# Will this change to a Trainium2 kernel pass its check?

The kernel runs 3 model parts in a row (dino, conformer, roberta) on the 8 cores of one Trainium2 chip. It is written with Tile and Bass and kept as a source tree under src/, which a build step joins into one file. The check builds it, runs it in the instruction-level simulator with the race detector on, and compares the outputs with a reference. The source before the change passes.

## The change

~~~diff
--- a/src/conformer/mlp.py
+++ b/src/conformer/mlp.py
@@ -78,12 +78,13 @@
     def part(self, j, lo, n):
         half, at = divmod(lo, 512)
         return self.c.part[j][:, half, at : at + n]
-    def down_own(self):
+    def down_own(self, others):
         c, nc = self.c, self.nc
         for i, ((lo, n), acc) in enumerate(zip(COLS, self.own_accs())):
             if i >= len(self.begun):
                 self.down_matmuls(acc, 0, lo, n, last=False)
-            add_rows(nc, acc, c.consts.ident[:], self.part(1, lo, n), last=True)
+            for j in (*others[i], 1):
+                add_rows(nc, acc, c.consts.ident[:], self.part(j, lo, n), last=j == 1)
             x, pre = c.x[:, lo : lo + n], c.pre[:, lo : lo + n]
             nc.vector.scalar_tensor_tensor(x, acc, 0.5, pre, op0=ALU.mult, op1=ALU.add)
             self.moments.count(x)
--- a/src/conformer/mlp_2.py
+++ b/src/conformer/mlp_2.py
@@ -1,7 +1,7 @@
 from src.common.names import ACTF, ALU, F32, P
 from src.common.turns import of_tile
-from src.conformer.config import OUT_GROUPS, SHARED_TURN
-from src.conformer.mlp import Mlp
+from src.conformer.config import D, OUT_GROUPS, SHARED_TURN
+from src.conformer.mlp import COLS, Mlp
 from src.conformer.norm import keep_warm, turn_of
 from src.conformer.traffic import hand_over, share_tokens
 def mlp_2(c, next_x, beside):
@@ -19,11 +19,11 @@
         mlp.up_slots_alone((1, 2, 3))
         c.f2up.end()
         mlp.down_others("sent")
-        for j in (2, 3):
-            part = c.part[j][:].rearrange("p a b -> p (a b)")
-            nc.vector.scalar_tensor_tensor(c.pre[:], part, 0.5, c.pre[:], op0=ALU.mult, op1=ALU.add)
+        for j, n in ((2, D), (3, COLS[0][1])):
+            part = c.part[j][:].rearrange("p a b -> p (a b)")[:, 0:n]
+            nc.vector.scalar_tensor_tensor(c.pre[:, 0:n], part, 0.5, c.pre[:, 0:n], op0=ALU.mult, op1=ALU.add)
         c.prog.preload(ACTF.Sqrt)
-        mlp.down_own()
+        mlp.down_own(((), (3,), (3,)))
         c.f2down.end()
         keep_warm(c, 2, mlp.moments.counts)
         c.stream.hold(final_rows(c, mlp.moments, next_x))
--- a/src/dino/down.py
+++ b/src/dino/down.py
@@ -50,6 +50,7 @@
                 ready.append(i)
                 beside(i)
         ps.end()
+        k.exchange.sent("pair_sent", [k.h2all[:, 0:G], k.hid[:], k.x2[:]], block=True)
         next_here = ahead()
         leave(ready.pop(0))
     send_home(k, next_here)
--- a/src/dino/traffic.py
+++ b/src/dino/traffic.py
@@ -3,9 +3,9 @@
 from src.common.names import CORES, DIE, P
 from src.dino.config import G, KH, KN, NC, NEXT_D, NEXT_T, T, TG, output_tile
 from src.dino.plan import FPC, NFC, OUT_CHUNKS
-ATTENTION = (*(f"h{c}" for c in range(NC)), "gotA", "gotB")
+ATTENTION = (*(f"h{c}" for c in range(NC)), "pair_sent", "gotA", "gotB")
 MLP = (
-    "ln2_0", "ln2_1", *(f"hid{c}" for c in range(NFC)), "x2", "rows", HOME_SENT,
+    "ln2_0", "ln2_1", *(f"hid{c}" for c in range(NFC)), "x2", "pair_sent", "rows", HOME_SENT,
     *sorted({f"next{m0}" for m0, _, _ in OUT_CHUNKS if m0 < KN}),
 )
 def open_attention(k):
@@ -14,8 +14,9 @@
     k.home.land_in_dram()
     k.exchange.open([k.h2all[:], k.hid_got[:], k.x2h[:], k.home.landed, *(x[:] for x in next_x)], MLP)
 def to_pair(k, sem, *copies):
-    k.exchange.go(Transfer.across(sem, 1, *copies))
+    k.exchange.go(Transfer.across(sem, 1, *copies, sent="pair_sent"))
 def exchange_heads(k):
+    k.exchange.sent("pair_sent", [h[:] for h in k.h_own], block=True)
     pattern = "R p (S t) -> S p R t"
     k.exchange.all_to_all("gotA", k.gotA[:], k.mixA[:], pattern)
     k.exchange.all_to_all("gotB", k.gotB[0 : P // 2], k.mixB[:], pattern)
--- a/src/roberta/stages.py
+++ b/src/roberta/stages.py
@@ -54,7 +54,7 @@
     steps.ffn.up(1, range(0, 1))
     steps.ffn.up_pipeline(1, range(1, 15))
     steps.ffn.up(1, range(15, 16))
-    steps("exp_ln dnB0 dnB1 dnB2 dnB3 fuB0 dnB20 dnB21 dnB22 dnB23 fuB2 dnB30 dnB31 dnB32 dnB33 fuB3 faB0 faB2 faB3")
+    steps("exp_ln dnB0 dnB1 dnB2 dnB3 fuB0 dnB20 dnB21 dnB22 dnB23 faB0 fuB2 dnB30 dnB31 dnB32 dnB33 fuB3 faB2 faB3")
     steps("fgB@x")
     steps.norm(1, 1).finish_half()
 def layers(k, before, backlog):
~~~

## Review

Nothing has been printed beyond the change itself. It touches the residual sums of the conformer MLP, the pair semaphores of dino, and the step order of roberta. What does down_own read and write in src/conformer/mlp.py, and which accumulators and parts does it use?

~~~text
$ cat -n src/conformer/mlp.py | sed -n '1,80p'
1	from src.common.matmul import Columns, accumulate, activate, add_rows, bank_slices
2	from src.common.names import ACTF, ALU, BF16, P
3	from src.common.order import Done, HandOff, fill_and_empty
4	from src.conformer.config import NT, QT, SLOTS
5	from src.conformer.norm import moments
6	from src.conformer.traffic import send_part
7	COLS = ((0, 512), (512, 320), (832, 192))
8	class Mlp:
9	    def __init__(self, c, name, up, down, bias):
10	        self.c, self.nc, self.name, self.up, self.down, self.bias, self.h = c, c.nc, name, up, down, bias, c.h
11	        self.hid = [c.ph.tile([P, QT, P], BF16, f"{name}_hid{j}") for j in range(SLOTS)]
12	        self.begun = []
13	    def hidden(self, j, banks, per=4):
14	        w_of, h_of = (lambda k, m: self.up(k, m * P, P)), (lambda k: self.h[j][:, k, :])
15	        return Columns(self.nc, bank_slices(banks, P, per), per, w_of, h_of, NT)
16	    def up_begin(self, j):
17	        return self.hidden(j, [self.c.acc2(f"{self.name}_up{j}")])
18	    def up_slot(self, j, between):
19	        sums = self.hidden(j, [self.c.acc(f"{self.name}_up{j}{half}") for half in range(2)])
20	        sums.whole(*range(0, 4))
21	        between()
22	        sums.whole(*range(4, 8))
23	        self.silu(j, sums)
24	    def silu(self, j, sums, tiles=range(QT)):
25	        pairs = [(m, (self.hid[j][:, m, :], sums.dst[m])) for m in tiles]
26	        return activate(self.nc, ACTF.Silu, pairs, lambda m: self.c.vec(self.bias, m))
27	    def up_slots_alone(self, slots):
28	        c = self.c
29	        accs = [c.acc2(f"{self.name}_up{j}") for j in slots[:2]]
30	        def group(j, sums, m):
31	            tiles = range(m, m + 4)
32	            return (lambda: sums.whole(*tiles)), (lambda: self.silu(j, sums, tiles)), [self.hid[j]] if m else []
33	        groups = [group(j, sums, m) for j, sums in self.hidden_of(slots, accs) for m in (0, 4)]
34	        read = [*self.up.tiles(), *(self.h[j] for j in slots)]
35	        fill_and_empty(c, f"{self.name}_up", groups, 4, read, [*accs, c.vec.block_of(self.bias).cols])
36	    def hidden_of(self, slots, accs):
37	        return [(j, self.hidden(j, [accs[i % 2]])) for i, j in enumerate(slots)]
38	    def down_matmuls(self, out, j, lo, n, **ends):
39	        hid_of, w_of = (lambda k: self.hid[j][:, k, :]), (lambda k: self.down(k, lo, n))
40	        return accumulate(self.nc, out, hid_of, w_of, range(QT), **ends)
41	    def down_others(self, sent, beside=None):
42	        c, nc = self.c, self.nc
43	        order = (2, 3, 1)
44	        parts = {j: [c.ph.tile([P, 512], BF16, f"{self.name}_part{j}{half}") for half in range(2)] for j in order}
45	        pair, both = [c.acc(f"{self.name}_dn0{half}") for half in range(2)], c.acc2(f"{self.name}_dn1")
46	        accs = [[t[:] for t in pair], [both[:, 0:512], both[:, 512:1024]]]
47	        pe, *others = runners = c.counters.runners("pe", "dve", "act")
48	        hands, copies, done = [HandOff(pe, e) for e in others], (nc.vector.tensor_copy, nc.scalar.copy), Done()
49	        with c.tc.tile_critical(name=f"{self.name}_down", done=done) as section:
50	            for i, j in enumerate(order):
51	                for half, (hand, copy) in enumerate(zip(hands, copies)):
52	                    acc, part = accs[i % 2][half], parts[j][half]
53	                    hand.run(lambda: self.down_matmuls(acc, j, half * 512, 512), lambda: copy(part[:], acc), ahead=2)
54	                    done.at(hand.emptied[-1], part)
55	                    if beside and not half and i < 2:
56	                        beside()
57	            for half, hand in enumerate(hands):
58	                done.at(hand.filled[-1], *self.down.tiles(), *(self.hid[j] for j in order))
59	                done.at(hand.emptied[-1], pair[half], both)
60	            if beside:
61	                done.at(hands[0].emptied[-1], c.diag, c.consts.ident, c.vec.block_of("taps").cols)
62	            done.end(*runners)
63	        for j in order:
64	            for half in range(2):
65	                send_part(c, self.name, j, half, parts[j][half][:], sent)
66	        self.parts = [t[:] for pair in parts.values() for t in pair]
67	        return section
68	    def own_begin(self):
69	        lo, n = COLS[0]
70	        self.begun = [self.own_acc(0)]
71	        self.down_matmuls(self.begun[0], 0, lo, n, last=False)
72	    def own_acc(self, i):
73	        return self.c.acc(f"{self.name}_own{i}")[:, 0 : COLS[i][1]]
74	    def own_accs(self):
75	        self.moments = moments(self.c, len(COLS))
76	        for i in range(len(COLS)):
77	            yield self.begun[i] if i < len(self.begun) else self.own_acc(i)
78	    def part(self, j, lo, n):
79	        half, at = divmod(lo, 512)
80	        return self.c.part[j][:, half, at : at + n]
~~~

The change adds a pair_sent semaphore to dino. How do open_attention, open_mlp, to_pair and exchange_heads use the exchange in src/dino/traffic.py?

~~~text
$ cat -n src/dino/traffic.py | sed -n '1,80p'
1	from src.common.exchange import HALF, Transfer, crosses
2	from src.common.home import HOME_SENT
3	from src.common.names import CORES, DIE, P
4	from src.dino.config import G, KH, KN, NC, NEXT_D, NEXT_T, T, TG, output_tile
5	from src.dino.plan import FPC, NFC, OUT_CHUNKS
6	ATTENTION = (*(f"h{c}" for c in range(NC)), "gotA", "gotB")
7	MLP = (
8	    "ln2_0", "ln2_1", *(f"hid{c}" for c in range(NFC)), "x2", "rows", HOME_SENT,
9	    *sorted({f"next{m0}" for m0, _, _ in OUT_CHUNKS if m0 < KN}),
10	)
11	def open_attention(k):
12	    k.exchange.open([k.h[:], k.gotA[:], k.gotB[:]], ATTENTION)
13	def open_mlp(k, next_x):
14	    k.home.land_in_dram()
15	    k.exchange.open([k.h2all[:], k.hid_got[:], k.x2h[:], k.home.landed, *(x[:] for x in next_x)], MLP)
16	def to_pair(k, sem, *copies):
17	    k.exchange.go(Transfer.across(sem, 1, *copies))
18	def exchange_heads(k):
19	    pattern = "R p (S t) -> S p R t"
20	    k.exchange.all_to_all("gotA", k.gotA[:], k.mixA[:], pattern)
21	    k.exchange.all_to_all("gotB", k.gotB[0 : P // 2], k.mixB[:], pattern)
22	    return k.nc.vector.tensor_copy(k.gotB[P // 2 : P, 0::2, :], k.gotB[0 : P // 2, 1::2, :])
23	def send_hidden(k, c):
24	    f = slice(c * FPC, (c + 1) * FPC)
25	    to_pair(k, f"hid{c}", *((k.hid_got[:, 1 - side, f, :], k.hid[:, side, f, :]) for side in range(2)))
26	def output_runs(side):
27	    return (0, KN, KN * side), (KN, KH - KN, 2 * KN + (KH - KN) * side)
28	def send_residual(k):
29	    def run(i):
30	        m, n, _ = output_runs(0)[i]
31	        first = lambda rank: output_runs(1 - rank % 2)[i][2]
32	        return k.x2h[:, 1, m : m + n], lambda rank: k.x2[:, first(rank) : first(rank) + n, :]
33	    to_pair(k, "x2", run(0), run(1))
34	def first_run(rank, part):
35	    return 8 * (rank % 2 ^ part) + G * (rank // 2)
36	def late_stores(k, next_x, backlog):
37	    rows = DIE * P
38	    for j, x in enumerate(next_x):
39	        backlog.add(k.home, lambda t, j=j: t[j * P : (j + 1) * P, 0:NEXT_D], x[:])
40	    landed = [lambda t: t[0:rows, NEXT_D:], *(lambda t, lo=lo: t[lo : lo + P, :] for lo in range(rows, T, P))]
41	    for view in landed:
42	        backlog.add(k.home, view, view(k.home.landed))
43	def place(c, landed, rank):
44	    m0, n, part = OUT_CHUNKS[c]
45	    first, col = first_run(rank, part), output_tile(m0, rank % 2)
46	    runs = landed.rearrange("(s p) n -> p s n", p=TG)
47	    return runs[:, first : first + G, col * P : (col + n) * P]
48	def pieces(rank, part):
49	    found = []
50	    for g in range(G):
51	        first = TG * (first_run(rank, part) + g)
52	        for tile in range(NEXT_T // P):
53	            lo, hi = max(first, P * tile), min(first + TG, P * (tile + 1))
54	            if lo < hi:
55	                found.append((tile, lo - P * tile, g, lo - first, hi - lo))
56	    return found
57	def hand_over(k, c, next_x):
58	    m0, n, part = OUT_CHUNKS[c]
59	    if m0 >= KN:
60	        return
61	    cols = lambda side: slice(output_tile(m0, side) * P, (output_tile(m0, side) + n) * P)
62	    def sends(rank):
63	        copies = []
64	        for i, (tile, row, g, at, size) in enumerate(sorted(pieces(rank, part), key=lambda piece: -piece[-1])):
65	            for j in range(DIE):
66	                core = tile // DIE * DIE + (rank + i + j) % DIE
67	                to, src = next_x[core ^ tile], k.rows[c][at : at + size, g, :]
68	                copies.append((core, to[row : row + size, cols(rank % 2)], src))
69	        return sorted(copies, key=lambda copy: not crosses(rank, copy[0]))
70	    acquire = [x[:, cols(side)] for x in next_x for side in range(2)]
71	    k.exchange.go_in_parts(Transfer(f"next{m0}", sends, acquire, engines=HALF // 2, sent=HOME_SENT), part == 1)
72	def send_home(k, behind):
73	    def copies(rank):
74	        for c, (m0, _, part) in enumerate(OUT_CHUNKS):
75	            to, src = place(c, k.home.landed, rank), k.rows[c][:]
76	            skip = DIE * P - TG * first_run(rank, part) if m0 < KN else 0
77	            if skip <= 0:
78	                yield to, src
79	            elif skip < G * TG:
80	                g, skip = divmod(skip, TG)
~~~

The change adds a wait after ps.end in src/dino/down.py. What stands before and after it, and which copies to the pair does this file start?

~~~text
$ cat -n src/dino/down.py | sed -n '1,80p'
1	from src.common.matmul import accumulate, copy, turn_tiles
2	from src.common.names import ALU, BF16, F32, P
3	from src.dino.config import FT, G, KN, TG, TL
4	from src.dino.plan import OUT_CHUNKS
5	from src.dino.traffic import hand_over, send_home
6	AHEAD = 5
7	def down(k, item, acc, half, fs=range(FT)):
8	    m, part = item
9	    w_of = lambda f: k.w_down(half * FT + f, m * P, P)
10	    h_of = lambda f: (k.hid if half == 0 else k.hid_got)[:, part, f, :]
11	    first, last = half == 0 and fs[0] == 0, half == 1 and fs[-1] == FT - 1
12	    accumulate(k.nc, acc, w_of, h_of, fs, first=first, last=last)
13	def finish_tile(k, item, acc, lease):
14	    m, part = item
15	    y = lease.tile([P, TL], BF16, "y")
16	    scale, residual = k.down_cols[:, 0, m : m + 1], k.x2h[:, part, m, :]
17	    k.nc.vector.scalar_tensor_tensor(out=y[:], in0=acc, scalar=scale, in1=residual, op0=ALU.mult, op1=ALU.add)
18	    return y
19	def mlp_down(k, next_x, beside, ahead):
20	    with k.areas["down"] as lease, k.areas["rows_ps"] as turned_ps:
21	        ps = k.areas["down_ps"]
22	        todo = [(c, (m, part)) for c, (m0, n, part) in enumerate(OUT_CHUNKS) for m in range(m0, m0 + n)]
23	        accs, ys, turned, ready = {}, {}, {}, []
24	        halves = [(i, 0) for i in range(AHEAD)] + [(i, 1) for i in range(AHEAD)]
25	        halves += [(i, half) for i in range(AHEAD, len(todo)) for half in (0, 1)]
26	        awaited = max(i for i, (_, (m, _)) in enumerate(todo) if m < KN)
27	        def leave(i):
28	            c, (m, _) = todo[i]
29	            m0, n, _ = OUT_CHUNKS[c]
30	            if m == m0:
31	                turned[c] = turned_ps.tile([TG, G, 512], BF16, "turned")
32	            to = lambda g: turned[c][:, g, (m - m0) * P : (m - m0 + 1) * P]
33	            y = ys.pop(i)
34	            turn_tiles(k.nc, to, lambda g: y[:, g * TG : (g + 1) * TG], k.consts.ident[:], range(G))
35	            if m == m0 + n - 1:
36	                copy(k.nc, k.rows[c][:], turned[c][:, :, 0 : n * P], on_act=i != awaited)
37	                hand_over(k, c, next_x)
38	        for i, half in halves:
39	            item = todo[i][1]
40	            if half == 0:
41	                accs[i] = ps.tile([P, 512], F32, "down")[:, 0:TL]
42	            at = FT // 2 if ready == [awaited] else FT
43	            down(k, item, accs[i], half, range(at))
44	            if ready:
45	                leave(ready.pop(0))
46	            if at < FT:
47	                down(k, item, accs[i], half, range(at, FT))
48	            if half == 1:
49	                ys[i] = finish_tile(k, item, accs.pop(i), lease)
50	                ready.append(i)
51	                beside(i)
52	        ps.end()
53	        next_here = ahead()
54	        leave(ready.pop(0))
55	    send_home(k, next_here)
56	    k.w_down.end()
57	    k.areas["mlp"].end()
58	    k.areas["keep"].end()
~~~

The change moves the step faB0 earlier in src/roberta/stages.py. How are steps such as dnB20, fuB0 and faB0 ordered in this file?

~~~text
$ cat -n src/roberta/stages.py | sed -n '1,80p'
1	from src.common.arena import BankQueue
2	from src.common.home import HOME_SENT
3	from src.common.names import ALU
4	from src.roberta.config import NL
5	from src.roberta.steps import Steps
6	from src.roberta.traffic import open_block, send_input_home
7	FIRST = """
8	    TA0 cA0@a kA0 TA1 cA1@a qA0 kA1 TA2 cA2@a qA1 kA2 TA3 cA3@a columns qA2 kA3 qA3 KeA0@a KeA1@a QeA0 QeA1
9	    VA0 VA1 TB0 cB0 TB1 cB1@a TB2 cB2 TB3 cB3@a VA2 VA3 VeA@a kB0 kB1 kB2 kB3 KeB0@a KeB1@a qB0 qB1 qB2 qB3
10	    QeB1 QeB0 VB0 VB1 SA1 MA1 SA0 MA0 rsA VB2 VB3 mTA1 mcA1@a VeB@a STA1 PA1 SB0 mTA0 mcA0 STA0 PA0 MB0
11	    PVA1 DA1 mTB0 mcB0 PVA0 xTA1 xcA1@a DA0 STB0 xTA0 xcA0@a PB0 SB1 RA1 OA10 OA11 uA1@a RA0 OA0 OA1 uA0@a
12	    MB1 rsB mTB1 mcB1 PVB0 DB0 STB1 PB1 RB1 xTB0 xcB0@a norm_columns RB0 aA1 PVB1 OB10 OB0 DB1 aA0 w16@v
13	    xTB1 xcB1@a gelu gA@p OB11 OB1 uB1@a uB0@a nA0 tA0 nA1 tA1 eA4@a tA2 eA0 eA6
14	    eA1 eA7 eA2 eA3 upA eA5@a yA0 yA1 yA2 geA4 geA5 geA6 geA0 geA1 geA7 yA3 geA12 geA8 geA9 geA2 geA3 geA13
15	    geA10 geA14 geA15 geA11
16	"""
17	ATTENTION = """
18	    fuB1 VA0 QA2 QA0 KA2 VA1 KA0 VA2 QA1 KA1 QA3 QeA0@a faB0 faB1 {after_B} fgB@x fnB0 ftB0 fnB1 VA3 ftB1 feB4@a
19	    KA3 ftB2 frB@p feB5@a KeA1@a feB0 feB1 VB0 feB2 feB3 feB6 feB7 KB2 KB3 VeA KB0 KB1 QeA1 KeB1 VB1 SA1 KeA0@a
20	    KeB0@a MA1 SA0 MA0 VB2 RA0 QB0 QB1 QeB0@a VB3 VeB@a mTA1 mTA0 mcA0 mcA1@a SB0 MB0 STA0 PA0 STA1 PA1 QB2 mTB0
21	    mcB0 PVA0 DA0 QB3 QeB1@a PVA1 DA1 xTA0 xcA0@a STB0 PB0 SB1 xTA1 xcA1 OA0 RA1 OA1 uA0@a OA10 OA11 uA1@a MB1
22	    mTB1 mcB1 PVB0 DB0 STB1 PB1 RB1 xTB0 xcB0@a RB0 aA0 {after_A} aA1 PVB1 OB10 OB0 gA@p DB1 nA0 z1 xTB1 xcB1@a
23	    gelu nA1 tA0 tA1 tA2 OB11 OB1 uB1@a eA0 uB0 eA1 eA6 eA2 eA7 eA4@a eA5@a eA3 upA yA0 geA0 geA1 geA2 geA3
24	    yA1 geA4 yA2 geA8 geA9 geA5 geA10 yA3 geA11 geA6 geA7 geA12 geA13 geA14 geA15
25	"""
26	def ffn(k, steps, layer, store, send_home):
27	    if layer == 0:
28	        k.areas["raw"].end()
29	    steps("w10 rA aB0 aB1 gB nB0 nB1" if layer == 0 else "w14 rA aB0 aB1 gB@p nB0 nB1")
30	    steps("DNA0 DNA1 tB0 eB0 eB1 eB2 eB3 tB1 tB2 eB4 eB5 eB6 eB7 DNA2")
31	    steps.ffn.up(1, range(0, 2))
32	    steps("DNA3 fuA0 fuA1 rB")
33	    send_home(layer, 0)
34	    steps.ffn.up(1, range(2, 4))
35	    send_home(layer, 1)
36	    steps("w6")
37	    if layer == 0:
38	        store(4)
39	    steps.ffn.up_pipeline(1, range(4, 9))
40	    steps("faA0 faA1 fgA@p fnA0 fnA1 frA@p")
41	    steps.ffn.up(1, range(9, 10))
42	    send_home(layer, 2)
43	    steps.ffn.up_pipeline(1, range(10, 15))
44	    steps.ffn.up(1, range(15, 16))
45	    send_home(layer, 3)
46	    steps("exp_ln dnB0 dnB1 dnB2 dnB3 fuB0 ftA0 feA0 feA1 feA2 feA3 ftA1 ftA2 feA4@a feA5@a feA6@a feA7@a")
47	    steps("dnB10 dnB11 dnB12 dnB13")
48	def last_ffn(k, steps, store):
49	    steps("rA aB0 aB1 gB@p nB0 nB1")
50	    steps("dnA0 dnA1 dnA2 dnA3 fuA0 tB0 eB0 eB1 eB2 eB3 tB1 tB2 eB4 eB5 eB6 eB7")
51	    steps("dnA10 dnA11 dnA12 dnA13 fuA1 rB faA0 faA1 fgA@p")
52	    store(8, k.last_pe)
53	    steps.norm(1, 0).finish_half()
54	    steps.ffn.up(1, range(0, 1))
55	    steps.ffn.up_pipeline(1, range(1, 15))
56	    steps.ffn.up(1, range(15, 16))
57	    steps("exp_ln dnB0 dnB1 dnB2 dnB3 fuB0 dnB20 dnB21 dnB22 dnB23 fuB2 dnB30 dnB31 dnB32 dnB33 fuB3 faB0 faB2 faB3")
58	    steps("fgB@x")
59	    steps.norm(1, 1).finish_half()
60	def layers(k, before, backlog):
61	    store = backlog.run
62	    def send_home(layer, turn):
63	        if layer == 0:
64	            send_input_home(k, before, turn, backlog)
65	    k.banks = BankQueue(k.arena.psum)
66	    k.spread_rows()
67	    open_block(k, before)
68	    scratch = k.consts.scratch[:, 0:1]
69	    k.nc.gpsimd.tensor_tensor(out=scratch, in0=scratch, in1=scratch, op=ALU.add)
70	    steps = None
71	    for layer in range(NL):
72	        steps = Steps(k, layer, steps)
73	        if layer == 0:
74	            steps(FIRST)
75	        else:
76	            k.banks.order()
77	            steps(ATTENTION.format(after_A="w16@v" if layer == 1 else "w12@v", after_B="w16@v"))
78	        if layer < NL - 1:
79	            ffn(k, steps, layer, store, send_home)
80	        else:
~~~

The new argument sent= and the call exchange.sent are used by the change, and src/dino/traffic.py imports Transfer from src/common/exchange.py. Which counts and which guard does sent use, and what does block do?

~~~text
$ cat -n src/common/exchange.py | sed -n '80,150p'
80	                follow(self.tc, sends[0], behind, "leave the queues to what has been sent")
81	            for t in uneven:
82	                if t.counts[rank]:
83	                    self.cc.wait_entry_barrier(synchronizes=[])
84	                    self._arrival(t, t.counts[rank])
85	        for t in transfers:
86	            if t.sent:
87	                left = self.leaving.setdefault(t.sent, [0] * CORES)
88	                for rank in range(CORES):
89	                    left[rank] += t.leaving(rank)
90	            if announce and t not in uneven:
91	                self._arrival(t, t.counts[0])
92	    def _send(self, arm, to, dst, src, transfer, lanes):
93	        pa = core_of_rank(arm, to)
94	        return self.cc.remote_dma(
95	            dst,
96	            src,
97	            remote_sem=self.sems[transfer.sem],
98	            pid=pa.pnc,
99	            routing_id=pa.rid,
100	            dma_engine_mask=engine_mask(arm, to, lanes),
101	            local_sem=self.sems[transfer.sent] if transfer.sent else None,
102	        )
103	    def _arrival(self, transfer, count):
104	        self.cc.wait_inc(self.sems[transfer.sem], count, acquire=transfer.acquire)
105	    def go_in_parts(self, transfer, last, behind=None):
106	        self.go(transfer, announce=False, behind=behind)
107	        self.unannounced.setdefault(transfer.sem, []).append(transfer)
108	        if last:
109	            self.arrived(*self.unannounced.pop(transfer.sem))
110	    def arrived(self, *transfers):
111	        sem, acquire = self.sems[transfers[0].sem], [ap for t in transfers for ap in t.acquire]
112	        counts = [sum(t.counts[rank] for t in transfers) for rank in range(CORES)]
113	        if len(set(counts)) == 1:
114	            return self.cc.wait_inc(sem, counts[0], acquire=acquire)
115	        for _, rank in self.arms(ENG.Pool):
116	            if counts[rank]:
117	                self.cc.wait_entry_barrier(synchronizes=[])
118	                self.cc.wait_inc(sem, counts[rank], acquire=acquire)
119	    def sent(self, name, srcs, block=False):
120	        counts = self.leaving.pop(name)
121	        wait = lambda n: self.cc.wait_inc(self.sems[name], n, acquire_for_writing=srcs, block_collective=block)
122	        if len(set(counts)) == 1:
123	            return wait(counts[0])
124	        for _, rank in self.arms(ENG.Pool):
125	            if counts[rank]:
126	                wait(counts[rank])
127	    def all_to_all(self, sem, dst, src, pattern):
128	        inc = self.cc.remote_dma_broadcast_einops(dst, src, remote_sem=self.sems[sem], rearrange=pattern)
129	        self.cc.wait_inc(self.sems[sem], inc, acquire=[dst])
~~~

The order of dino phases is not yet known. Where are h2all, h_own, hid, x2, exchange_heads, open_mlp, open_attention and mlp_down placed and called in src/dino?

~~~text
$ grep -rnE 'h2all|h_own|exchange_heads|open_mlp|open_attention|mlp_down|h_peer|send_hidden|send_residual|hid =|hid_got|x2\b' src/dino
src/dino/down.py:10:    h_of = lambda f: (k.hid if half == 0 else k.hid_got)[:, part, f, :]
src/dino/down.py:19:def mlp_down(k, next_x, beside, ahead):
src/dino/sidejobs.py:16:            parts = [(slice(0, P), k.h_own[t])]
src/dino/sidejobs.py:18:            parts = [(slice(0, P), k.h_peer[t - NC])]
src/dino/sidejobs.py:20:            parts = [(slice(0, E), k.h_own[last_c]), (slice(E, P), k.h_peer[last_c])]
src/dino/sidejobs.py:48:                to = k.x2[:, :, g * TG : (g + 1) * TG]
src/dino/traffic.py:8:    "ln2_0", "ln2_1", *(f"hid{c}" for c in range(NFC)), "x2", "rows", HOME_SENT,
src/dino/traffic.py:11:def open_attention(k):
src/dino/traffic.py:13:def open_mlp(k, next_x):
src/dino/traffic.py:15:    k.exchange.open([k.h2all[:], k.hid_got[:], k.x2h[:], k.home.landed, *(x[:] for x in next_x)], MLP)
src/dino/traffic.py:18:def exchange_heads(k):
src/dino/traffic.py:23:def send_hidden(k, c):
src/dino/traffic.py:25:    to_pair(k, f"hid{c}", *((k.hid_got[:, 1 - side, f, :], k.hid[:, side, f, :]) for side in range(2)))
src/dino/traffic.py:28:def send_residual(k):
src/dino/traffic.py:32:        return k.x2h[:, 1, m : m + n], lambda rank: k.x2[:, first(rank) : first(rank) + n, :]
src/dino/traffic.py:33:    to_pair(k, "x2", run(0), run(1))
src/dino/projections.py:26:        at, h = self.COLS[what], (k.h_peer if peer else k.h_own)[c]
src/dino/projections.py:44:        k, h = self.k, self.k.h_own[self.t]
src/dino/ln2.py:34:            x2 = k.x2[:, m0:m1, self.tok]
src/dino/ln2.py:36:            k.nc.vector.tensor_tensor(out=x2, in0=y, in1=x2, op=ALU.add)
src/dino/ln2.py:48:        nc.scalar.copy(xb[:, h], k.x2[:, h, tok])
src/dino/ln2.py:56:            out=c[:, h], in0=mean, scalar=-1.0 / D, in1=k.x2[:, h, tok], op0=ALU.mult, op1=ALU.add
src/dino/guard.py:79:    chunks = ((joined[:, :, 0:E], k.h_own[NC - 1]), (joined[:, :, E:P], k.h_peer[NC - 1]))
src/dino/plan.py:96:        self.x2 = keep.tile([P, KT, TL], F32, "x2")
src/dino/plan.py:103:        self.h_own = [self.h[:, c, :, :] for c in range(NC - 1)] + [half[0]]
src/dino/plan.py:104:        self.h_peer = [self.h[:, NC + c, :, :] for c in range(NC - 1)] + [half[1]]
src/dino/plan.py:118:        self.h2all = mlp.tile([P, 2 * G, KT, TG], BF16, "h2all")
src/dino/plan.py:119:        self.h2 = [self.h2all[:, s, :, :] for s in range(2 * G)]
src/dino/plan.py:120:        self.hid, self.hid_got = (mlp.tile([P, 2, FT, TL], BF16, n) for n in ("hid", "hid_got"))
src/dino/attention.py:9:from src.dino.traffic import exchange_heads
src/dino/attention.py:134:        done.at(v_emptied, k.vec.cols, k.bo_ls, k.x2)
src/dino/attention.py:149:    k.got_all = exchange_heads(k)
src/dino/ln1.py:37:        to = self.k.h_own[self.c][:, half * HALF : (half + 1) * HALF]
src/dino/ln1.py:41:        to_pair(k, f"h{c}", (k.h_peer[c][:], k.h_own[c][:]))
src/dino/gate_up.py:6:from src.dino.traffic import output_runs, send_hidden, send_residual
src/dino/gate_up.py:16:    h_of = lambda j: k.h2all[:, sets[0] : sets[-1] + 1 : step, j, :]
src/dino/gate_up.py:47:    send_hidden(k, c)
src/dino/gate_up.py:61:            send_residual(k)
src/dino/gate_up.py:64:    k.areas["mlp"].end("h2all")
src/dino/gate_up.py:76:        own = k.x2[:, first : first + 2 * n, :].rearrange("p (s n) t -> p s (n t)", s=2)[:, bass.ds(side, 1), :]
~~~

src/dino/gate_up.py line 64 ends h2all in the area mlp, while the added wait in src/dino/down.py names h2all as a source. Hazards so far: use of an ended tile, counts of pair_sent, semaphore limits, waits of the Pool queue against remote cores, the read-lock order of part 3, and the roberta banks. Where does the end stand relative to the sends?

~~~text
$ cat -n src/dino/gate_up.py | sed -n '1,80p'
1	import concourse.bass as bass
2	from src.common.matmul import accumulate
3	from src.common.names import ACTF, ALU, F32, P, spread_inner
4	from src.dino.config import FT, G, KN, KT, TG, TL
5	from src.dino.plan import FPC
6	from src.dino.traffic import output_runs, send_hidden, send_residual
7	SPLIT = 8
8	class Accs:
9	    def __init__(self, gate, up, fresh):
10	        self.gate, self.up, self.fresh = gate, up, fresh
11	    @classmethod
12	    def side_by_side(cls, bank, at, n, first):
13	        return cls(bank[:, at : at + n], bank[:, at + n : at + 2 * n], (first, False))
14	def gate_up_matmuls(k, f, sets, accs):
15	    step = sets[1] - sets[0] if len(sets) > 1 else 1
16	    h_of = lambda j: k.h2all[:, sets[0] : sets[-1] + 1 : step, j, :]
17	    for acc, weights, new in zip((accs.gate, accs.up), (k.gate, k.up), accs.fresh):
18	        w_of = lambda j: weights[f // FPC](j, (f % FPC) * P, P)
19	        accumulate(k.nc, acc, w_of, h_of, range(KT), first=new, skip_group_check=True)
20	def gate_up_store(k, f, sets, accs):
21	    nc, n = k.nc, len(sets) * TG
22	    act = k.areas["gates"].tile([P, 2 * TL], F32, "act")
23	    nc.scalar.activation(act[:, 0:n], accs.gate, ACTF.Silu, bias=k.vec("b_gate", f))
24	    at = 0
25	    for side in (0, 1):
26	        mine = [s for s in sets if s // G == side]
27	        if mine:
28	            g0, m = mine[0] % G, len(mine) * TG
29	            nc.vector.scalar_tensor_tensor(
30	                out=k.hid[:, side, f, g0 * TG : g0 * TG + m],
31	                in0=accs.up[:, at : at + m],
32	                scalar=k.vec("b_up", f),
33	                in1=act[:, at : at + m],
34	                op0=ALU.add,
35	                op1=ALU.mult,
36	            )
37	            at += m
38	def gate_up_tile(k, f, sets, banks):
39	    n = len(sets) * TG
40	    if len(banks) == 1:
41	        accs = Accs.side_by_side(banks[0], 0, n, True)
42	    else:
43	        accs = Accs(banks[0][:, 0:n], banks[1][:, 0:n], (True, True))
44	    gate_up_matmuls(k, f, sets, accs)
45	    gate_up_store(k, f, sets, accs)
46	def finish_chunk(k, c):
47	    send_hidden(k, c)
48	    k.gate[c].end()
49	    k.up[c].end()
50	def rest_of_hidden(k):
51	    for f in range(SPLIT, FT):
52	        i = 2 * (f % 4)
53	        banks = [k.areas["mlp_ps"].tile([P, 512], F32, f"b{b}") for b in (i, i + 1)]
54	        gate_up_tile(k, f, [0, 1, 2, 3], banks)
55	        if f % FPC == FPC - 1:
56	            finish_chunk(k, f // FPC)
57	        if f == FT - 2:
58	            make_residual(k)
59	        if f == SPLIT:
60	            k.stream.upto(k.w_down)
61	            send_residual(k)
62	    for name in ("gates", "mlp_ps"):
63	        k.areas[name].end()
64	    k.areas["mlp"].end("h2all")
65	def make_residual(k):
66	    nc, side = k.nc, k.own_side
67	    scale, bias = k.down_cols[:, 0], k.down_cols[:, 1]
68	    for m, n, _ in output_runs(0):
69	        first = 0 if m == 0 else 2 * KN
70	        for to, name in ((scale, "ls_m"), (bias, "b_down")):
71	            src = k.vec(name, first, 2 * n).rearrange("p (s n) -> p s n", s=2)[:, bass.ds(side, 1), :]
72	            nc.vector.tensor_copy(to[:, m : m + n].unsqueeze(1), src)
73	    nc.vector.tensor_mul(bias, bias, scale)
74	    for m, n, _ in output_runs(0):
75	        first = 0 if m == 0 else 2 * KN
76	        own = k.x2[:, first : first + 2 * n, :].rearrange("p (s n) t -> p s (n t)", s=2)[:, bass.ds(side, 1), :]
77	        own, added = own.rearrange("p o (n t) -> p (o n) t", t=TL), spread_inner(bias[:, m : m + n], TL)
78	        nc.vector.tensor_tensor(out=k.x2h[:, 0, m : m + n], in0=own, in1=added, op=ALU.add)
79	    nc.vector.tensor_tensor(out=k.x2h[:, 1], in0=k.x2h[:, 1], in1=spread_inner(bias, TL), op=ALU.add)
~~~

src/dino/gate_up.py line 64 ends h2all before the new wait. In src/common/arena.py, how does Lease.end free the bytes, and what does BankQueue do?

~~~text
$ cat -n src/common/arena.py | sed -n '80,150p'
80	            return self.memory.take(n, f"{self.name}.{tag}")
81	        if self.at is None:
82	            self.at = self.memory.take(self.area.size, self.name)
83	        return self.at + self.used - n
84	    def end(self, *tags):
85	        if self.area.whole:
86	            assert not tags, "it ends as a whole"
87	            self.memory.give(self.at)
88	            self.rings, self.used, self.at = {}, 0, None
89	            return
90	        for tag in tags or list(self.rings):
91	            ring = self.rings.pop(tag)
92	            self.used -= ring.size * ring.bufs
93	            self.memory.give(ring.at)
94	    def __enter__(self):
95	        return self
96	    def __exit__(self, kind, *_):
97	        if kind is None:
98	            self.end()
99	class BankQueue:
100	    def __init__(self, psum):
101	        self.psum, self.at = psum, psum.take(BANK * BANKS, "banks")
102	        self.free = list(range(BANKS))
103	        self.held = {}
104	    def bank(self, shape, dtype=F32, n=1):
105	        free = self.free
106	        starts = [b for b in free if n == 1 or (b % 2 == 0 and b + 1 in free)]
107	        first = min(starts, key=lambda b: max(free.index(b + i) for i in range(n)))
108	        for i in range(n):
109	            free.remove(first + i)
110	        t = self.psum.place(self.at + BANK * first, shape, dtype, f"b{first}")
111	        self.held[id(t)] = (t, range(first, first + n))
112	        return t
113	    def release(self, t):
114	        self.free.extend(self.held.pop(id(t))[1])
115	    def order(self):
116	        ((_, (held,)),) = self.held.values()
117	        self.free.sort(key=lambda b: (b // 2 != held // 2, b))
118	    def end(self):
119	        assert not self.held
120	        self.psum.give(self.at)
~~~

The order of the dino phases after gate_up is open. Where does src/ call mlp_down, rest_of_hidden and open_mlp, and which areas are declared with which sizes?

~~~text
$ grep -rnE 'Area\(|mlp_down|rest_of_hidden|open_mlp|open_attention|place_mlp' src
src/dino/down.py:19:def mlp_down(k, next_x, beside, ahead):
src/dino/traffic.py:11:def open_attention(k):
src/dino/traffic.py:13:def open_mlp(k, next_x):
src/dino/plan.py:9:    Area("keep", 13, whole=True),
src/dino/plan.py:10:    Area("x_in", 23),
src/dino/plan.py:11:    Area("ln1", 14),
src/dino/plan.py:12:    Area("attention", 74),
src/dino/plan.py:13:    Area("exps", 12),
src/dino/plan.py:14:    Area("exact", 22),
src/dino/plan.py:15:    Area("mlp", 48),
src/dino/plan.py:16:    Area("ln2", 6),
src/dino/plan.py:17:    Area("gates", 4, bufs=3),
src/dino/plan.py:18:    Area("down", 1, bufs=3),
src/dino/plan.py:19:    Area("turned_ps", banks=2),
src/dino/plan.py:20:    Area("qk_ps", banks=6, bufs=2),
src/dino/plan.py:21:    Area("attention_ps", banks=8),
src/dino/plan.py:22:    Area("mlp_ps", banks=8),
src/dino/plan.py:23:    Area("down_ps", banks=5, bufs=5),
src/dino/plan.py:24:    Area("rows_ps", banks=2, bufs=2),
src/dino/plan.py:116:    def place_mlp(self):
src/dino/gate_up.py:50:def rest_of_hidden(k):
src/schedule.py:12:from src.dino.down import mlp_down
src/schedule.py:13:from src.dino.gate_up import rest_of_hidden
src/schedule.py:17:from src.dino.traffic import late_stores, open_attention, open_mlp
src/schedule.py:35:        open_attention(k)
src/schedule.py:38:        k.place_mlp()
src/schedule.py:40:        open_mlp(k, self.conformer.xs)
src/schedule.py:42:        rest_of_hidden(k)
src/schedule.py:48:        mlp_down(k, self.conformer.xs, self.beside_down, self.start.turn)
src/common/program.py:14:        self.consts = Constants(self.nc, self.arena.areas("program", Area("constants", 3, whole=True))["constants"])
src/roberta/plan.py:9:    Area("x_in", 4),
src/roberta/plan.py:10:    Area("keep", 50),
src/roberta/plan.py:11:    Area("raw", 8),
src/roberta/plan.py:12:    Area("small", 9, whole=True, bufs=2),
src/roberta/plan.py:13:    Area("acts", 12),
src/roberta/plan.py:14:    Area("probs", 4, bufs=2),
src/roberta/plan.py:15:    Area("z", 4, bufs=2),
src/roberta/plan.py:16:    Area("zn", 4, bufs=2),
src/roberta/plan.py:17:    Area("residuals", 6, bufs=3),
src/roberta/plan.py:18:    Area("home", 4),
(51 lines in all)
~~~

Lease.end in src/common/arena.py line 93 returns the bytes to the plan. The bytes of h2all are thus free at gate_up line 64, and the added wait names h2all later. Which phases and tiles does src/schedule.py put between them?

~~~text
$ cat -n src/schedule.py | sed -n '1,80p'
1	import contextlib
2	from src.common.names import BF16, P
3	from src.common.program import Program
4	from src.common.stream import BRISK, EASY, FIRM
5	from src.conformer.attention import attention
6	from src.conformer.conv import convolution
7	from src.conformer.mlp_1 import Start, mlp_1
8	from src.conformer.mlp_2 import mlp_2
9	from src.conformer.plan import Conformer
10	from src.conformer.traffic import open_early, open_late
11	from src.dino.attention import attend
12	from src.dino.down import mlp_down
13	from src.dino.gate_up import rest_of_hidden
14	from src.dino.ln2 import oproj_ln2_gate_up
15	from src.dino.plan import Dino
16	from src.dino.start import ln1_and_qk
17	from src.dino.traffic import late_stores, open_attention, open_mlp
18	from src.roberta.plan import Roberta
19	from src.roberta.stages import layers
20	from src.roberta.start import prepare
21	def run(tc, ins, outs):
22	    with contextlib.ExitStack() as stack:
23	        schedule = Schedule(Program(tc, stack), ins, outs)
24	        with tc.manual_schedule():
25	            schedule.run_dino()
26	            schedule.run_conformer()
27	            schedule.run_roberta()
28	class Schedule:
29	    def __init__(self, prog, ins, outs):
30	        self.prog, self.ins, self.outs = prog, ins, outs
31	        self.stream, self.backlog = prog.stream, prog.backlog
32	    def run_dino(self):
33	        k = self.dino = Dino(self.prog, self.ins[0], self.outs[0])
34	        k.place_attention()
35	        open_attention(k)
36	        ln1_and_qk(k)
37	        attend(k)
38	        k.place_mlp()
39	        self.conformer = Conformer(self.prog, self.ins[1], self.outs[1])
40	        open_mlp(k, self.conformer.xs)
41	        oproj_ln2_gate_up(k)
42	        rest_of_hidden(k)
43	        self.conformer.plan_loads()
44	        self.conformer.place()
45	        self.conformer.make_constants()
46	        self.stream.upto(self.conformer.f1up, depth=EASY)
47	        self.start = Start(self.conformer)
48	        mlp_down(k, self.conformer.xs, self.beside_down, self.start.turn)
49	    def beside_down(self, i):
50	        if i == 9:
51	            self.start.count_early(0, 1, 2, 3)
52	        if i == 10:
53	            bank = self.dino.areas["down_ps"].tile([P, 1024], BF16, "vectors", tag="down")
54	            self.start.normalize(bank)
55	            self.stream.upto(self.conformer.f1down, behind=self.start.counted, depth=FIRM)
56	    def run_conformer(self):
57	        c = self.conformer
58	        late_stores(self.dino, c.xs, self.backlog)
59	        open_early(c)
60	        mlp_1(c, self.start, lambda: self.backlog.run(4))
61	        attention(c, lambda: self.backlog.run(2))
62	        c.areas["x_in"].end()
63	        self.roberta = Roberta(self.prog, self.ins[2], self.outs[2])
64	        open_late(c, self.roberta.x_in)
65	        convolution(c)
66	        mlp_2(c, self.roberta.x_in, self.beside_mlp_2)
67	    def beside_mlp_2(self, what):
68	        if what == "up":
69	            self.stream.upto(self.roberta.w[0, "w_v"], depth=BRISK)
70	            prepare(self.roberta)
71	        elif what == "rows":
72	            self.stream.upto(self.roberta.w[0, "w_o"], depth=BRISK)
73	            self.stream.upto(self.roberta.w[0, "w_up"], depth=FIRM)
74	    def run_roberta(self):
75	        layers(self.roberta, self.conformer.home, self.backlog)
76	        assert not self.backlog.todo
~~~

The hazard that weighs most is a wait on h2all after its bytes went to another tile. What do the documents say of tiles placed by offset on overlapping bytes, and of their release?

~~~text
$ grep -rnE 'offset=|overlap.*(tile|slot)|releas.*(tile|slot)' docs/trainium-docs/programming-models/02-tile.md
(library or docs, not printed)
~~~

For tiles placed with offset=, line 48 of the page 02-tile.md says that a tile's first write is held until the tiles written before it on its bytes have been used for the last time. Between gate_up line 64 and the new wait, src/schedule.py lines 43 to 48 run conformer.place, make_constants and a load of f1up. Which of the tiles made by make_constants in the conformer are written, and on which engine?

~~~text
$ grep -rnE 'def make_constants|nc[.](vector|scalar|gpsimd)[.]|[.]tile\(' src/conformer/plan.py
39:        self.xs = [self.areas["x_in"].tile([P, D], BF16, f"x_{j}") for j in range(SLOTS)]
60:        rot = self.rot_in = area.tile([P, 2, 64], BF16, "rot_in")
66:        self.h = [keep.tile([P, NT, P], BF16, f"h{j}") for j in range(SLOTS)]
67:        self.part = {j: keep.tile([P, 2, 512], BF16, f"part{j}") for j in (1, 2, 3)}
68:        self.q_recv, self.k_recv, self.mix_recv = (keep.tile([P, CORES, P], BF16, f"{t}_recv") for t in ("q", "k", "mix"))
69:        self.v_recv = keep.tile([P, CORES, P + 2], BF16, "v_recv")
70:        self.x = keep.tile([P, D], F32, "x")
71:        self.pre = keep.tile([P, D], F32, "pre")
72:        sides = lambda name: [keep.tile([P, 2, b - a, HALO], BF16, f"{name}{a}") for a, b in HALO_TILES]
75:        return self.areas["singles"].tile([P, 512 if dtype == F32 else 1024], dtype, name, tag="single")
77:        return self.areas["doubles"].tile([P, 1024], F32, name, tag="double")
78:    def make_constants(self):
81:        self.swap = self.areas["parameters"].tile([P, P], BF16, "swap")
82:        self.nc.gpsimd.memset(self.swap[:], 0.0)
83:        self.nc.gpsimd.memset(self.v_recv[:, :, P : P + 2], 1.0)
90:        self.rot_twice = self.areas["parameters"].tile([P, 2, 2, 64], BF16, "rot_twice")
91:        self.nc.vector.tensor_copy(self.rot_twice[:], self.rot_in[:].unsqueeze(2).broadcast_to([P, 2, 2, 64]))
94:        self.cosT, self.sinT = (self.areas["parameters"].tile([P, P], BF16, n) for n in ("cosT", "sinT"))
99:        nc.vector.tensor_copy(self.cosT[:], turned[:, 0:P])
100:        nc.vector.tensor_scalar(self.sinT[0:64, :], turned[0:64, P : 2 * P], -1.0, None, ALU.mult)
101:        nc.vector.tensor_copy(self.sinT[64:P, :], turned[64:P, P : 2 * P])
103:        out = self.areas["parameters"].tile([P, NT], F32, out_name)
104:        self.nc.vector.tensor_scalar(out[:], self.vec(name, first, NT), factor, None, ALU.mult)
114:            self.nc.vector.tensor_scalar(self.diag[:, i, :], self.consts.ident[:], tap, 0.5, ALU.mult, ALU.mult)
~~~

make_constants writes swap and v_recv from gpsimd after the end of h2all. By line 48 of 02-tile.md the first write of a tile placed with offset= is held until the tiles written before it on its bytes have been used for the last time. That page text does not print which tile gets the bytes of h2all. What does the check of the changed kernel report?

## Verdict

1. The change gives dino's pair sends a local semaphore, pair_sent, and waits for it on Pool in exchange_heads and, for the MLP, in src/dino/down.py after ps.end. The second wait names h2all. Before, the sends had no local_sem (src/common/exchange.py line 101).
2. src/dino/gate_up.py line 64 gives back the bytes of h2all earlier. Then src/schedule.py lines 43 to 48 plan and place conformer tiles, write constants (Pool memsets at src/conformer/plan.py lines 82 and 83), load f1up, and run mlp_down with its y tiles.
3. The first write of a tile placed with offset= is held until the tiles written before it on its bytes have been used for the last time (02-tile.md line 48). That last use is now the new wait. It stands on Pool behind those memsets and behind the hand_over sends, which read rows, made from y. A tile on the bytes of h2all that feeds any of these closes a cycle. The exact offsets were not read, so this is likely, not shown.
4. Counts: leaving is summed per rank and popped once per block (lines 86 to 90 and 120 of src/common/exchange.py); to_pair's pair_sent is in the lists of both attention and MLP. Limits on semaphores were not read.
5. Conformer: part 3 is added by DVE for columns 0 to 511 and by PE for 512 to 1023, with factor 0.5 either way. No value is lost on these lines.
6. Roberta: faB0 moves forward from behind fuB3 to between dnB23 and fuB2. Its norm code and BankQueue use were not read, so this stays open.
7. The cycle of step 3 weighs most: deadlock.

Forecast: deadlock.

## The check

~~~text
tile_stack_dino_conformer_roberta_b.py: 48 modules, 3652 lines
E   concourse.bass_interp.DeadlockException: Deadlock detected!
E   Tile y_5901 (needed by I-5902, InstTensorScalarPtr from src/dino/down.py:17) is waiting for a slot of tag 'dino down.y.352' of pool 'sbuf' (bufs=3); live tiles on the bytes of that tag's free slots: h2all_2654.
E   If tiles on the same bytes must be live at the same time, give one of them other bytes, for example with offset= or a larger ring window.
Core 0 deadlocked waiting for tile slot y_5901 (space=SB, bytes=36864, tag=Some("dino down.y.352_sbuf_95")) in I-5902
(cores stuck: [0]; every core's waits and its program are in check.log)
1 failed
~~~

## Finding the cause

The build named y_5901 on the bytes of h2all_2654, which fits the likely cycle of the verdict. A separate count for the h2 sends could be waited for before gate_up line 64. Where does lib/concourse/tile.py define wait_inc, acquire_for_writing and the limit on sems of a block?

~~~text
$ grep -rnE 'block_collective|acquire_for_writing|sems: int|sems must|too many sem' lib/concourse/tile.py
(library or docs, not printed)
~~~

The number of semaphores in the MLP block decides whether one more can be added. Which values do NFC, OUT_CHUNKS and FPC have in src/dino/plan.py?

~~~text
$ grep -rnE '^(NFC|FPC|OUT_CHUNKS|FC|DR)|NFC|OUT_CHUNKS' src/dino/plan.py
26:FC = 512
27:NFC = FH // FC
28:FPC = FC // P
29:DR = 4
31:OUT_CHUNKS = ((0, 2, 0), (0, 2, 1), (2, 2, 0), (2, 2, 1), (4, 2, 0), (4, 2, 1))
61:        self.gate, self.up = ([self._gate_up(name, c) for c in range(NFC)] for name in ("w_gate", "w_up"))
123:        self.rows = [mlp.tile([TG, G, n * P], BF16, f"rows{c}") for c, (_, n, _) in enumerate(OUT_CHUNKS)]
~~~

The wait for the h2 sends should stand behind the last of them. Where do oproj_ln2_gate_up and its side work send the two h2 groups?

~~~text
$ cat -n src/dino/ln2.py | sed -n '75,120p'
75	def oproj_ln2_gate_up(k):
76	    lease = k.areas["ln2"]
77	    pairs, thirds = range(8), range(8, SLOTS)
78	    bank = lambda i: k.areas["mlp_ps"].tile([P, 512], F32, f"b{i}")
79	    k.stream.upto(k.up[1], behind=k.got_all, depth=EASY)
80	    y = [Sums(k, g, [bank(2 * g), bank(2 * g + 1)]) for g in range(G)]
81	    st = [bank(4), bank(5)]
82	    y[0].add(pairs)
83	    y[1].add(pairs[0:2])
84	    y[0].add(thirds)
85	    y[0].to_residual()
86	    ln = ln2(k, 0, lease, st[0])
87	    next(ln)
88	    y[1].add(pairs[2:4])
89	    next(ln)
90	    y[1].add(pairs[4:7])
91	    next(ln, None)
92	    k.stream.upto(k.gate[2], behind=k.ln2_done, depth=EASY)
93	    k.stream.upto(k.up[2], depth=STEADY)
94	    k.stream.upto(k.up[3], depth=BRISK)
95	    y[1].add([*pairs[7:], *thirds])
96	    for w in k.w_o:
97	        w.end()
98	    k.stream.upto(k.w_down.loads[5], depth=BRISK)
99	    y[1].to_residual()
100	    ln = ln2(k, 1, lease, st[1])
101	    next(ln)
102	    held = []
103	    for f in range(SPLIT):
104	        if f % 3 == 0:
105	            room = bank((6, 7, 0)[f // 3])
106	        accs = Accs.side_by_side(room, (f % 3) * 2 * TG, TG, f % 3 == 0)
107	        gate_up_matmuls(k, f, [0], accs)
108	        held.append(accs)
109	        if f in LN2_STEPS:
110	            next(ln, None)
111	    for f, accs in enumerate(held):
112	        gate_up_store(k, f, [0], accs)
113	    for i, (sets, f) in enumerate([(s, f) for s in ([1], [2, 3]) for f in range(SPLIT)]):
114	        gate_up_tile(k, f, sets, [bank((1, 2, 3, 4, 5, 6, 7)[i % 7])])
115	        if sets == [2, 3] and f % FPC == FPC - 1:
116	            finish_chunk(k, f // FPC)
117	    lease.end()
~~~

The conformer block lists its own semaphores in src/conformer/traffic.py, which gives a size that passed the check before. How many semaphores does its largest block open?

~~~text
$ cat -n src/conformer/traffic.py | sed -n '1,50p'
1	from src.common.exchange import HALF, Transfer
2	from src.common.names import CORES, P
3	from src.conformer.config import HALO_TILES, OUT_GROUPS
4	_PARTS = ("p10", "p11", "p2", "p3")
5	QUERY_SLOTS = (range(4, 8), range(0, 4))
6	STEP_SLOTS = (4, 5, 6, 7, 3, 2, 1, 0)
7	MIX_SHARES = {4: 6, 5: 6, 6: 6, 7: 3, 3: 3, 2: 2, 1: 1}
8	EARLY = (
9	    *(f"f1_{t}" for t in _PARTS), "p_sent", *(f"q{i}" for i in range(len(QUERY_SLOTS))), "q_sent", "k", "v",
10	    "mix_sent", *(f"mix{s}" for s in sorted(set(MIX_SHARES.values()))),
11	)
12	LATE = (
13	    *(f"f2_h{j}" for j in (1, 2, 3)), *(f"f2_{t}" for t in _PARTS), *(f"halo{g}" for g in range(len(HALO_TILES))),
14	    "sent", "x_sent", *(f"x{i}" for i in range(len(OUT_GROUPS))),
15	)
16	def open_early(c):
17	    recv = [t[:] for t in (c.q_recv, c.k_recv, c.v_recv, c.mix_recv, *c.part.values())]
18	    c.exchange.open(recv, EARLY)
19	def open_late(c, next_x):
20	    recv = [t[:] for t in (*c.halo_recv, *c.h[1:], *c.part.values())]
21	    c.exchange.open([*recv, next_x[:, 1, :]], LATE)
22	def share_tokens(c):
23	    c.exchange.go(*(Transfer.across(f"f2_h{j}", j, (c.h[j][:], c.h[0][:]), sent="sent") for j in (1, 2, 3)))
24	def send_part(c, name, j, half, src, sent):
25	    sem = f"{name}_p{j}{half if j == 1 else ''}"
26	    t = Transfer.across(sem, j, (c.part[j][:, half, :], src), sent=sent)
27	    c.exchange.go_in_parts(t, j == 1 or half == 1)
28	def all_to_all(c, name, dst, src):
29	    c.exchange.all_to_all(name, dst, src, "R p S n -> S p R n")
30	def send_queries(c, src):
31	    def group(i, slots):
32	        sends = lambda rank: [(rank ^ s, c.q_recv[:, s, :], src[:, rank ^ s, :]) for s in slots]
33	        return Transfer(f"q{i}", sends, engines=HALF // 2, sent="q_sent")
34	    c.exchange.go(*(group(i, slots) for i, slots in enumerate(QUERY_SLOTS)))
35	def send_mix(c, s, src):
36	    sem = f"mix{MIX_SHARES[s]}"
37	    transfer = Transfer.across(sem, s, (c.mix_recv[:, s, :], src), engines=HALF, sent="mix_sent")
38	    c.exchange.go_in_parts(transfer, s == MIX_SHARES[s])
39	def send_halo(c, g):
40	    recv, src, shape = c.halo_recv[g], c.edges[g], c.edges[g].shape
41	    zeros = c.consts.zeros[:, 0 : shape[2] * shape[3]].rearrange("p (a b) -> p a b", b=shape[3])
42	    def sends(rank):
43	        left, right = src[:, 0, :, :], src[:, 1, :, :]
44	        last = rank == CORES - 1
45	        to_left = (rank - 1, recv[:, 1, :, :], left) if rank else (rank, recv[:, 0, :, :], zeros)
46	        to_right = (rank, recv[:, 1, :, :], zeros) if last else (rank + 1, recv[:, 0, :, :], right)
47	        return [to_left, to_right]
48	    c.exchange.go(Transfer(f"halo{g}", sends, acquire=[recv[:]], engines=HALF, sent="sent"))
49	def hand_over(c, next_x, i):
50	    lo, n = OUT_GROUPS[i]
~~~

With the change MLP lists ln2 2, hid 4, x2, pair_sent, rows, home_sent, next 2, thus 12; EARLY of the conformer lists 15. The grep pointed to lib/concourse/tile.py lines 629 to 771 for waits. Which rules hold for one more executed wait?

~~~text
$ cat -n lib/concourse/tile.py | sed -n '625,704p'
(library or docs, not printed)
~~~

The grep pointed to lib/concourse/tile.py lines 733 to 806 for the method itself. Which accesses does a blocking wait hold back, and which does it wait for?

~~~text
$ cat -n lib/concourse/tile.py | sed -n '728,807p'
(library or docs, not printed)
~~~

The build stopped before it could report on other parts of the change. Does check.log show any further complaint, or a deadlock chain that names the instructions around y_5901?

~~~text
$ grep -rnE 'h2all|y_5901|I-5902|waiting for' check.log
2:Core 0, ins I-5920, InstMatmult from src/common/matmul.py:39 deadlocked waiting for instruction I-5902, InstTensorScalarPtr from src/dino/down.py:17 to complete in instruction I-5920
3:Core 0, ins I-5921, InstMatmult from src/common/matmul.py:39 deadlocked waiting for instruction I-5902, InstTensorScalarPtr from src/dino/down.py:17 to complete in instruction I-5921
4:Core 0, ins I-5921, InstMatmult from src/common/matmul.py:39 deadlocked waiting for instruction I-5920, InstMatmult from src/common/matmul.py:39 to start in instruction I-5921
5:Core 0, ins I-5923, InstTensorScalarPtr from src/dino/down.py:17 deadlocked waiting for instruction I-5902, InstTensorScalarPtr from src/dino/down.py:17 to start in instruction I-5923
6:Core 0, ins I-5924, InstMatmult from src/common/matmul.py:4 deadlocked waiting for instruction I-5921, InstMatmult from src/common/matmul.py:39 to start in instruction I-5924
7:Core 0, ins I-5925, InstMatmult from src/common/matmul.py:4 deadlocked waiting for instruction I-5924, InstMatmult from src/common/matmul.py:4 to start in instruction I-5925
8:Core 0, ins I-5926, InstMatmult from src/common/matmul.py:4 deadlocked waiting for instruction I-5925, InstMatmult from src/common/matmul.py:4 to start in instruction I-5926
9:Core 0, ins I-5927, InstMatmult from src/common/matmul.py:4 deadlocked waiting for instruction I-5926, InstMatmult from src/common/matmul.py:4 to start in instruction I-5927
10:Core 0, ins I-5928, InstMatmult from src/common/matmul.py:4 deadlocked waiting for instruction I-5927, InstMatmult from src/common/matmul.py:4 to start in instruction I-5928
11:Core 0, ins I-5929, InstMatmult from src/common/matmul.py:4 deadlocked waiting for instruction I-5928, InstMatmult from src/common/matmul.py:4 to start in instruction I-5929
12:Core 0, ins I-5930, InstMatmult from src/common/matmul.py:4 deadlocked waiting for instruction I-5929, InstMatmult from src/common/matmul.py:4 to start in instruction I-5930
13:Core 0, ins I-5931, InstMatmult from src/common/matmul.py:4 deadlocked waiting for instruction I-5930, InstMatmult from src/common/matmul.py:4 to start in instruction I-5931
14:Core 0, ins I-5932, InstMatmult from src/common/matmul.py:4 deadlocked waiting for instruction I-5931, InstMatmult from src/common/matmul.py:4 to start in instruction I-5932
15:Core 0, ins I-5933, InstMatmult from src/common/matmul.py:4 deadlocked waiting for instruction I-5932, InstMatmult from src/common/matmul.py:4 to start in instruction I-5933
16:Core 0, ins I-5934, InstMatmult from src/common/matmul.py:4 deadlocked waiting for instruction I-5933, InstMatmult from src/common/matmul.py:4 to start in instruction I-5934
17:Core 0, ins I-5935, InstMatmult from src/common/matmul.py:4 deadlocked waiting for instruction I-5934, InstMatmult from src/common/matmul.py:4 to start in instruction I-5935
[cut]
~~~

The chain showed I-5920 and I-5921 waiting for I-5902. The docstring of wait_inc in lib/concourse/tile.py says that, of this core's later accesses to the buffers in acquire_for_writing=, the writes wait and the reads do not; with block_collective=True the later sends, signals and waits of this collective are held too. Does the kernel pass with the whole pair_sent wait placed before h2all is given back?

The message names y_5901, first written by I-5902 at src/dino/down.py line 17, and h2all_2654, still live on its bytes. src/dino/gate_up.py line 64 gives back the bytes of h2all and the area down takes them for y. The change then names h2all again in exchange.sent after ps.end in src/dino/down.py, so its last use lies behind the tiles that need its bytes. The cycle: I-5902 waits for that last use; the transposes I-5920 and I-5921 wait for I-5902; the new wait shares the issue order of the Pool queue with the hand_over sends and stands behind them. The added line in src/dino/down.py set it off.

~~~diff
--- a/src/dino/down.py
+++ b/src/dino/down.py
@@ -50,7 +50,6 @@
                 ready.append(i)
                 beside(i)
         ps.end()
-        k.exchange.sent("pair_sent", [k.h2all[:, 0:G], k.hid[:], k.x2[:]], block=True)
         next_here = ahead()
         leave(ready.pop(0))
     send_home(k, next_here)
--- a/src/dino/gate_up.py
+++ b/src/dino/gate_up.py
@@ -61,6 +61,7 @@
             send_residual(k)
     for name in ("gates", "mlp_ps"):
         k.areas[name].end()
+    k.exchange.sent("pair_sent", [k.h2all[:, 0:G], k.hid[:], k.x2[:]], block=True)
     k.areas["mlp"].end("h2all")
 def make_residual(k):
     nc, side = k.nc, k.own_side
~~~

The scheduler should find an order, because the last use of h2all now precedes every tile traced after gate_up. All ln2, hid and x2 sends are issued by then, so the count can be reached. The check likely passes; the roberta step order, whose norm code was not read, is the remaining risk.

~~~text
tile_stack_dino_conformer_roberta_b.py: 48 modules, 3652 lines
Relative error of output 0 in the simulator: 2.994e-03
Relative error of output 1 in the simulator: 4.661e-03
Relative error of output 2 in the simulator: 7.079e-03
1 passed
~~~

The fix was run again with one part left out at a time (lines of the changed kernel):
- src/dino/down.py:53: needed; without it: E   KeyError: 'pair_sent'
- src/dino/gate_up.py:64: needed; without it: E   AssertionError: sends whose sources nobody has waited for

## Why

src/dino/gate_up.py gives the bytes of h2all back at line 64, and the area down places y on them. The change named h2all again in the pair_sent wait in src/dino/down.py, after ps.end. The build stopped in Tile's scheduler: y_5901 waited for a slot on which h2all_2654 was still live, and I-5920 and I-5921 waited for y's first write, I-5902. That the new wait stands behind the hand_over sends comes from the source order; the printed chain does not show it. With the wait moved, unaltered, ahead of the end of h2all, the check passed, the conformer and roberta edits still in place.

To carry away: in these runs the kernel failed when h2all was named in a wait traced after y had been placed on its bytes, and held when its last naming preceded its end.

Read before the verdict: src/conformer/mlp.py:1-80, src/dino/traffic.py:1-80, src/dino/down.py:1-80, src/roberta/stages.py:1-80, src/common/exchange.py:80-150, src/dino/gate_up.py:1-80, src/common/arena.py:80-150, src/schedule.py:1-80.
